# Will this change to a Trainium2 kernel pass its check?

The kernel runs 3 model parts in a row (olmo, olmoed, whisper) on the 8 cores of one Trainium2 chip. It is written with Tile and Bass and kept as a source tree under src/, which a build step joins into one file. The check builds it, runs it in the instruction-level simulator with the race detector on, and compares the outputs with a reference. The source before the change passes.

## The change

~~~diff
--- a/src/common/handover.py
+++ b/src/common/handover.py
@@ -11,7 +11,7 @@
     add = lambda m: k.nc.vector.tensor_tensor(out=x[rows, w * m : w * (m + 1)], in0=halves[rows, m], in1=halves[rows, die + m], op=ALU.add)
     return [add(m) for m in ms]
 def store_slots(k, out, slots, queue=None):
-    store(k, out.rearrange("(r t) (b c) -> (t b) r c", r=CORES, b=8), slots, queue)
+    return store(k, out.rearrange("(r t) (b c) -> (t b) r c", r=CORES, b=8), slots, queue)
 def store(k, out, rows, queue=None):
-    (queue or k.nc.scalar).dma_start(out=out, in_=rows)
+    return (queue or k.nc.scalar).dma_start(out=out, in_=rows)
 
--- a/src/olmo/ffn.py
+++ b/src/olmo/ffn.py
@@ -40,16 +40,16 @@
         p.wait(nc.gpsimd, "summed", 1)
 def down_sum(k, ps, i, n, ms):
     hidden = lambda m: k.hT[i][m // 2][:, m % 2]
-    weight = lambda m: k.wd[m // 2][:, m % 2, 512 * n : 512 * (n + 1)]
+    weight = lambda m: k.wd[m][:, 512 * n : 512 * (n + 1)]
     contract(k, ps[:], hidden, weight, ms, ms[0] == 0, ms[-1] == FT - 1)
 def down_copy(k, ps, i, n, copy):
     copy(k.part[i][n][:], ps[:])
     k.ex.send(k.part_all[i][:, 512 * n : 512 * (n + 1)], k.part[i][n][:], f"part{i}", rearrange="R (S t) f -> S (R t) f")
 def down_by_arrival(k, i, banks, copies):
     ps = [k.bank(b, [P, 512], F32, "dn") for b in banks]
-    for q in range(FT // 2):
+    for m in range(FT):
         for n in range(4):
-            down_sum(k, ps[n], i, n, range(2 * q, 2 * q + 2))
+            down_sum(k, ps[n], i, n, range(m, m + 1))
     for n in range(4):
         down_copy(k, ps[n], i, n, copies[n])
 def down_units(k, i, banks, copies):
--- a/src/olmo/loads.py
+++ b/src/olmo/loads.py
@@ -2,7 +2,7 @@
 from src.common.place import own
 from src.common.rope import angle_load
 from src.common.stream import Load, as_row
-from src.olmo.config import CW, D, E, F, KT, NT, TOK
+from src.olmo.config import CW, D, E, F, FT, KT, NT, TOK
 from src.olmo.plan import DEPTH
 def gain_load(k):
     k.tile("gain_row", [1, 3, CW], area="rows")
@@ -34,9 +34,9 @@
             k.gu_loads.append(Load((t, views[j][:, lo:hi, :, :])))
             for r in range(lo, hi):
                 k.wgu[j, r], k.wgu_tile[j, r] = t[:, r - lo, :, :], t
-    k.wd = [k.tile(f"wd{q}", [P, 2, D], area="down") for q in range(4)]
+    k.wd = [k.tile(f"wd{m}", [P, D], area="down") for m in range(FT)]
     src = k.ins["w_down"].rearrange("(k p) n -> p k n", p=P)
-    k.down_loads = [Load((t, t[:, j], src[:, 2 * q + j, :])) for q, t in enumerate(k.wd) for j in range(2)]
+    k.down_loads = [Load((t, src[:, m, :])) for m, t in enumerate(k.wd)]
 def load_own_rows(k):
     rows = k.ins["x"].rearrange("(i r) d -> r i d", i=NT)[own(k, TOK), :, :]
     k.stream.now(k.tile("xown", [P, NT, CW])[:], rows.rearrange("t i (b c) -> (t b) i c", b=8), k.nc.scalar)
--- a/src/olmo/plan.py
+++ b/src/olmo/plan.py
@@ -25,8 +25,8 @@
         "y_own1": ([P, YW], F32),
         "ssq_all0": ([2 * CORES, P], F32),
         "ssq_all1": ([2 * CORES, P], F32),
+        "mix_all0": ([P, CORES, H, P],),
         "mix_all1": ([P, CORES, H, P],),
-        "mix_all0": ([P, CORES, H, P],),
     },
     sets=("ssq0", "ssq1", "mix0", "mix1"),
     reuse={
--- a/src/olmo/stages.py
+++ b/src/olmo/stages.py
@@ -119,15 +119,15 @@
     y_norm(k, 1)
     y_part(k, 1)
     gate_up_open(k, 1)
-    gate_up(k, 1, range(0, 1))
+    gate_up(k, 1, range(0, 3))
     square_rows(k, fold_partials(k, 0, 1), 0)
     own_sums(k, 0, 0)
     own_rows(k, 0)
-    gate_up(k, 1, (1,))
+    gate_up(k, 1, (3,))
     norm_and_add(k, 0, 2, k.tile("rows0", [P, CW])[:])
     rows_to_all(k, k.rows0[:], next_x)
     sent = k.ex.let_go(k.rows0[0:1, 0:1])
-    gate_up(k, 1, range(2, 9))
+    gate_up(k, 1, range(4, 9))
     for t in range(9, 14):
         k.fill.add(gate_up, k, 1, (t,))
     k.fill.add(second_hidden, k)
--- a/src/olmoed/loads.py
+++ b/src/olmoed/loads.py
@@ -1,6 +1,7 @@
 from src.common.rope import angle_load
 from src.common.stream import Load, as_row, by_partition
-from src.olmoed.config import D, DC, DT, F, HL, KT, X, XC, XT
+from src.olmoed.config import D, DC, DT, HL, X, XC, XT
+from src.olmoed.plan import DOWN_AT, GATE_UP_AT
 def small_load(k):
     ins = k.ins
     k.maps("w", "wd")
@@ -21,22 +22,21 @@
         shape = list(src.shape)[1:]
         out.append(Load((k.tile(name, shape, area=area, at=None if at is None else at + step * n), src[n])))
     return out
-def gate_up_loads(k, c, names, experts=range(XC)):
+def gate_up_loads(k, c, name, experts=range(XC)):
     loads = []
-    for n in names:
-        for e in experts:
-            src = k.ins[n][e].rearrange("(b p j) f -> b p j f", b=4, j=4)[2 * c : 2 * c + 2]
-            tiles = [f"{n}{e}_{2 * c + h}" for h in range(2)]
-            loads += block_loads(k, tiles, src, f"gu{c}", 8 * e + 32 * (n == "w_up"), 4)
-            k.w |= {(n, e, 2 * c + h): getattr(k, t) for h, t in enumerate(tiles)}
+    for e in experts:
+        src = k.ins[name][e].rearrange("(b p j) f -> b p j f", b=4, j=4)[2 * c : 2 * c + 2]
+        tiles = [f"{name}{e}_{2 * c + h}" for h in range(2)]
+        loads += block_loads(k, tiles, src, *GATE_UP_AT[name, c][e], 4)
+        k.w |= {(name, e, 2 * c + h): getattr(k, t) for h, t in enumerate(tiles)}
     return loads
 def down_loads(k):
     loads = []
-    for x in range(XT):
+    for x, (area, at) in enumerate(DOWN_AT):
         src = by_partition(k.ins["w_down"][x])
         n = 4 if x < XT - 1 else 2
         for i in range(0, 4, n):
-            t = k.tile(f"wd{x}_{i}", [128, n, DT], area="gu0", at=4 * x + i)
+            t = k.tile(f"wd{x}_{i}", [128, n, DT], area=area, at=at + i)
             loads.append(Load((t, src[:, i : i + n])))
             for j in range(n):
                 k.wd[x, i + j] = t[:, j]
@@ -52,7 +52,9 @@
 def attention_loads(k):
     return [x for n in ("w_q", "w_k", "w_v") for x in head_loads(k, n)] + out_loads(k)
 def expert_loads(k):
-    return gate_up_loads(k, 0, ("w_gate",), (2, 3)) + gate_up_loads(k, 1, ("w_up",), (0, 1, 2))
+    return gate_up_loads(k, 0, "w_gate", (2, 3, 0, 1))
+def more_expert_loads(k):
+    return gate_up_loads(k, 0, "w_up") + gate_up_loads(k, 1, "w_up", (0, 1))
 def late_expert_loads(k):
-    return gate_up_loads(k, 0, ("w_gate",), (0, 1)) + gate_up_loads(k, 1, ("w_up",), (3,)) + gate_up_loads(k, 1, ("w_gate",))
+    return gate_up_loads(k, 1, "w_gate") + gate_up_loads(k, 1, "w_up", (2, 3))
 
--- a/src/olmoed/plan.py
+++ b/src/olmoed/plan.py
@@ -4,11 +4,12 @@
 from src.olmo.plan import flat
 from src.olmoed.config import DT, F, T, TEAM
 AREAS = {
-    "gu0": Span("low"),
+    "low": Span("low"),
+    "mid": Span("mid"),
     "attn": Span("high"),
-    "gu1": Span("mid", 0, 64, over=("attn",)),
+    "high": Span("high", over=("attn",)),
     "const": Span("const", 5.75, 2.25),
-    "early": Span("low", 0, 16, over=("gu0",)),
+    "early": Span("low", 0, 16, over=("low",)),
     "xT": Span("turn", 0, 4),
     "junk": Span("turn", 12, 4),
     "rows": Span("turn", 20, 4),
@@ -23,6 +24,13 @@
     "late": Span("rest", 26, 12.75, over=("out", "over_b")),
     "cols": Span("rest", 38.75, 1),
 }
+GATE_UP_AT = {
+    ("w_gate", 0): (("high", 0), ("high", 8), ("low", 16), ("low", 24)),
+    ("w_up", 0): (("low", 32), ("low", 40), ("low", 48), ("low", 56)),
+    ("w_gate", 1): (("mid", 0), ("mid", 8), ("mid", 16), ("mid", 24)),
+    ("w_up", 1): (("high", 16), ("high", 24), ("low", 0), ("low", 8)),
+}
+DOWN_AT = [("low", 16 + 4 * x) for x in range(12)] + [("high", 4 * x) for x in range(4)]
 TURN = (0, 1, 2, 3)
 TURN_LATER = (4, 0, 1, 2, 3)
 BANK = {"warm": 5, "sums0": 6, "sums1": 7}
--- a/src/olmoed/stages.py
+++ b/src/olmoed/stages.py
@@ -6,7 +6,7 @@
 from src.olmoed.config import DC, F, T
 from src.olmoed.constants import own_tokens, spread_expert_gain, spread_gates, spread_input_gain
 from src.olmoed.experts import exchange_hidden, gate_up_half, gather_tokens, hidden, token_rms
-from src.olmoed.loads import down_loads, expert_loads, gate_up_loads, late_expert_loads
+from src.olmoed.loads import down_loads, expert_loads, late_expert_loads, more_expert_loads
 from src.olmoed.plan import TURN_LATER
 from src.olmoed.outproj import send_partial_rows, send_residual_rows
 from src.olmoed.qkv import input_rms, project, transpose_x
@@ -33,24 +33,25 @@
     k.fill.emit(2)
     raw_scores(k)
     k.stream(expert_loads(k))
-    k.fill.emit(3)
+    k.fill.emit(4)
+    k.banks.take_turns(TURN_LATER)
     norm_factors(k)
     attend(k)
 def partial_rows(k):
-    sent = send_partial_rows(k)
-    k.fill.emit(1)
-    k.banks.take_turns(TURN_LATER)
-    k.stream(gate_up_loads(k, 0, ("w_up",)), behind=sent)
+    send_partial_rows(k)
+    k.stream(more_expert_loads(k))
     k.fill.emit(4)
     spread_gates(k)
     spread_expert_gain(k)
     assign_slots(k)
+    k.fill.emit(1)
     slots_on_partitions(k)
+    k.fill.emit(1)
     count_tokens(k)
+def finished_rows(k):
+    send_residual_rows(k)
     k.fill.drain()
     k.stream(late_expert_loads(k))
-def finished_rows(k):
-    send_residual_rows(k)
 def experts(k):
     keep_warm(k, 10, "warm")
     gather_tokens(k)
--- a/src/schedule.py
+++ b/src/schedule.py
@@ -1,5 +1,6 @@
 from src.common.handover import add_halves, store, store_slots, sums_to_all, sums_to_rank0
 from src.common.isa import P
+from src.common.order import follow
 from src.olmo import plan as olmo_plan
 from src.olmo import stages as olmo_stages
 from src.olmo.config import D
@@ -61,9 +62,13 @@
     with whisper.ex.phase(whisper_plan.PHASE, whisper_stages.receive_buffers(whisper)):
         whisper_stages.self_attention_half(whisper)
         whisper_stages.cross_attention_half(whisper)
-        store(olmo, olmo.out[0:P, :], olmoed.x[:], whisper.nc.sync)
-        store_slots(olmo, olmo.out[P:, :], olmo.out_all, whisper.nc.sync)
-        store(olmoed, olmoed.out[:, :], whisper.x[:], whisper.nc.sync)
-        whisper_stages.last_half(whisper)
+        whisper_stages.last_norm(whisper)
+        stores = [
+            store(olmo, olmo.out[0:P, :], olmoed.x[:], whisper.nc.sync),
+            store_slots(olmo, olmo.out[P:, :], olmo.out_all, whisper.nc.sync),
+            store(olmoed, olmoed.out[:, :], whisper.x[:], whisper.nc.sync),
+        ]
+        follow(whisper.tc, stores[0].ins, whisper.gates["ln_m"], "stores behind an exchange")
+        whisper_stages.last_product(whisper)
     store(whisper, whisper.out[:, :], whisper.recf[:].rearrange("t r c -> t (r c)"), whisper.nc.sync)
 
--- a/src/whisper/plan.py
+++ b/src/whisper/plan.py
@@ -10,7 +10,7 @@
     "x": Span("turn", 8, 4),
     "const": Span("rest", 4, 4),
     "act_c": Span("rest", 8, 14),
-    "recv": Span("rest", 22),
+    "recv": Span("rest", 23.75),
 }
 EARLY = ("w_k", "w_v", "w_q", "w_ck", "w_cq", "w_o")
 BANK = {"k0": 0, "k1": 1, "k2": 2, "t0": 3, "S0": 4, "S0a": 4, "S0b": 5, "S1": 6, "S1a": 6, "S1b": 7}
--- a/src/whisper/stages.py
+++ b/src/whisper/stages.py
@@ -51,6 +51,8 @@
     k.stream(down_loads(k), behind=k.gates["maxima"])
     cross_attention(k, diag)
     cross_output(k)
-def last_half(k):
-    mlp(k, ln_gathered(k, k.rec2, k.gb_m, k.c.ident[0:T, 0:T], "m"))
+def last_norm(k):
+    k.hT_m = ln_gathered(k, k.rec2, k.gb_m, k.c.ident[0:T, 0:T], "m")
+def last_product(k):
+    mlp(k, k.hT_m)
 
~~~

## Review

The diff moves the exchange entries mix_all0 and mix_all1, shifts the recv span of whisper from 22 to 23.75, and re-plans the olmoed weights. Which spans do the olmo areas take, how are the exchange buffers reused, and which areas hold "down" and the mix buffers?

~~~text
$ cat -n src/olmo/plan.py | sed -n '1,75p'
1	from src.common.arena import Span
2	from src.common.exchange import Phase
3	from src.common.isa import BF, CORES, F32, P
4	from src.olmo.config import CW, H, YW
5	AREAS = {
6	    "gate_up": Span("low"),
7	    "attn": Span("mid", 0, 12),
8	    "down": Span("mid", over=("attn",)),
9	    "x": Span("high", 0, 8),
10	    "xT": Span("high", 8, 8),
11	    "rope": Span("high", 16, 14),
12	    "rows": Span("high", 30, 2),
13	    "over": Span("turn"),
14	    "const": Span("const", 4.5, 1.25),
15	    "recv": Span("rest", 4, 18.5),
16	    "small": Span("rest", 30),
17	}
18	GU_BANKS = ((0, 1, 2, 3), (4, 5, 6, 7))
19	PHASE = Phase(
20	    "recv",
21	    {
22	        "y_all0": ([P, CORES, YW], F32),
23	        "y_all1": ([P, CORES, YW], F32),
24	        "y_own0": ([P, YW], F32),
25	        "y_own1": ([P, YW], F32),
26	        "ssq_all0": ([2 * CORES, P], F32),
27	        "ssq_all1": ([2 * CORES, P], F32),
28	        "mix_all1": ([P, CORES, H, P],),
29	        "mix_all0": ([P, CORES, H, P],),
30	    },
31	    sets=("ssq0", "ssq1", "mix0", "mix1"),
32	    reuse={
33	        "y0": "ssq0", "sums": "ssq0", "rows1": "ssq0", "y1": "ssq1", "part1": "ssq1",
34	        "part0": "mix0", "parts": "mix0", "hidden": "mix0", "x": "mix1", "x2": "mix1",
35	    },
36	)
37	def flat(t):
38	    t = t[:].rearrange("p r c -> p (r c)").bitcast(BF) if len(t.shape) == 3 else t[:].rearrange("p r h t -> p (r h t)")
39	    return t[:, 0 : CORES * CW]
40	def receive_again(k):
41	    k.part_all = [flat(k.mix_all0), flat(k.y_all0)]
42	    k.out_all = k.mix_all1[:].rearrange("p r h t -> p r (h t)")
43	DEPTH = 4
~~~

The olmo recv span is rest from 4 for 18.5, out_all is the bytes of mix_all1 (line 42), and down is on mid while the mix buffers are on rest. The diff reorders these buffers and delays the store of out_all. Which spans and receive buffers does whisper put on rest and turn, which may overlap out_all?

~~~text
$ cat -n src/whisper/plan.py | sed -n '1,60p'
1	from src.common.arena import Span
2	from src.common.exchange import Phase
3	from src.common.isa import F32
4	from src.whisper.config import COLS, GH, HALF, PAD, T
5	AREAS = {
6	    "early": Span("mid", 0, 64),
7	    "later": Span("low"),
8	    "act": Span("turn", 12),
9	    "act_m": Span("turn", 0, 8),
10	    "x": Span("turn", 8, 4),
11	    "const": Span("rest", 4, 4),
12	    "act_c": Span("rest", 8, 14),
13	    "recv": Span("rest", 22),
14	}
15	EARLY = ("w_k", "w_v", "w_q", "w_ck", "w_cq", "w_o")
16	BANK = {"k0": 0, "k1": 1, "k2": 2, "t0": 3, "S0": 4, "S0a": 4, "S0b": 5, "S1": 6, "S1a": 6, "S1b": 7}
17	PHASE = Phase(
18	    "recv",
19	    {
20	        **{name: ([128, n * (8 * HALF + PAD)],) for name, n in (("recs_f", 3), ("recmA", 1), ("recmB", 2))},
21	        "rec1": ([T, 8, 86], F32),
22	        "mrec": ([T, GH], F32),
23	        "orec": ([128, GH, HALF],),
24	        "rec2": ([T, 8, 86], F32),
25	        "recd0": ([T, 8, COLS // 2],),
26	        "recd1": ([T, 8, COLS // 2],),
27	        "recf": ([T, 8, COLS],),
28	    },
29	    sets=("mix", "x1", "maxima", "outputs", "mixA", "mixB", "x2", "down0", "down1", "rows"),
30	)
31	PLAN = {
32	    "warm0": 26, "warm_a": 3, "qkvw": 4, "e3w": 14, "e4w": 17, "e5w": 2, "ln_m": 4,
33	    "e1": 14, "e2": 18, "ln_c": 3, "cq": 2, "per_pair": 2,
34	    "rescale_at": 5,
35	    "piece": 1280,
36	    "kv_order": "T00 T01 T10 T11 T20 T21 K00 T30 K01 T31 K02 K03 T40 K04 T41 K05 K06 T50 K07 T51 K08 K09 "
37	                "K10 K11 K12 K13 K14 K15 K16 K17 K18 K19 H0 H2 H4 H6 H8 "
38	                "V00 V01 V10 V11 V20 V21 V30 V31 V40 V41 V50 V51",
39	    "v_evac": "AAADDD",
40	}
~~~

How large is each olmo receive buffer?

~~~text
$ grep -rnE '^(CW|YW|H|HL|D|P|CORES|T|X|XT|XC|DT|DC|F|NT|TEAM|KT|FT|TOK|[A-Z, ]+) = |Span\(|"(rest|turn|low|mid|high|const)": |class Span|def receive_buffers|gates\[|last_half|store_slots' src
src/olmoed/down.py:4:HALF = DT // 2
src/olmoed/routing.py:7:    nc.vector.tensor_scalar(out=mask[:], in0=k.gates[:], scalar1=0.0, scalar2=None, op0=ALU.not_equal)
src/olmoed/routing.py:36:    nc.vector.tensor_copy(out=cols[:, 0:XC], in_=k.gates[:, XT:])
src/olmoed/config.py:2:T = 128
src/olmoed/config.py:3:D = 2048
src/olmoed/config.py:4:DC = D // CORES
src/olmoed/config.py:5:TR = T // CORES
src/olmoed/config.py:6:HL = 2
src/olmoed/config.py:7:HD = 128
src/olmoed/config.py:8:X = 32
src/olmoed/config.py:9:XC = X // CORES
src/olmoed/config.py:10:TEAM = 4
src/olmoed/config.py:11:XT = XC * TEAM
src/olmoed/config.py:12:DT = D // TEAM
src/olmoed/config.py:13:F = 512
src/olmoed/config.py:14:CAP = 32
src/olmoed/config.py:15:KT = D // 128
src/olmoed/config.py:16:EPS = 1e-05
src/olmoed/config.py:18:STEP = 7
src/olmoed/overflow.py:50:        out=gate[:], in0=k.slot[:, XT:], scalar=float(CAP), in1=k.gates[:, XT:], op0=ALU.is_ge, op1=ALU.mult
src/olmoed/constants.py:35:    for out, at in ((k.gates[:, 0:XT], of_team(k, XT, TEAM)), (k.gates[:, XT:], own(k, XC))):
src/olmoed/plan.py:6:AREAS = {
src/olmoed/plan.py:7:    "gu0": Span("low"),
src/olmoed/plan.py:8:    "attn": Span("high"),
src/olmoed/plan.py:9:    "gu1": Span("mid", 0, 64, over=("attn",)),
src/olmoed/plan.py:10:    "const": Span("const", 5.75, 2.25),
src/olmoed/plan.py:11:    "early": Span("low", 0, 16, over=("gu0",)),
src/olmoed/plan.py:12:    "xT": Span("turn", 0, 4),
src/olmoed/plan.py:13:    "junk": Span("turn", 12, 4),
src/olmoed/plan.py:14:    "rows": Span("turn", 20, 4),
src/olmoed/plan.py:15:    "hidden": Span("turn", 0, 12, over=("xT",)),
src/olmoed/plan.py:16:    "over_a": Span("turn", 12, over=("junk", "rows")),
src/olmoed/plan.py:17:    "over_c": Span("turn", 0, 12, over=("xT", "hidden")),
src/olmoed/plan.py:18:    "tail": Span("turn", 12, over=("junk", "rows", "over_a")),
src/olmoed/plan.py:19:    "x": Span("rest", 0, 4),
src/olmoed/plan.py:20:    "slots": Span("rest", 22.5, 3.5),
src/olmoed/plan.py:21:    "out": Span("rest", 26, 4),
src/olmoed/plan.py:22:    "over_b": Span("rest", 26, 12.75, over=("out",)),
src/olmoed/plan.py:23:    "late": Span("rest", 26, 12.75, over=("out", "over_b")),
src/olmoed/plan.py:24:    "cols": Span("rest", 38.75, 1),
(142 lines in all)
~~~

Whisper recv is rest from 22 onwards (23.75 after the change); olmo recv ends at 22.5 of rest. The list of the last look was cut, so the sizes are not yet shown. What are GH, HALF, PAD and COLS, and where are the physical regions defined?

~~~text
$ grep -rnE '^(CW|YW|H|HD|GH|HALF|PAD|COLS|CORES|P|T|D|NT|F|FT|E|TOK|FC|REGIONS?)(, [A-Z]+)* = |"?(low|mid|high|turn|rest|const)"?[:=,] *[(0-9]|class (Span|Arena|Phase)|KIB|1024' src
src/olmoed/down.py:4:HALF = DT // 2
src/olmoed/config.py:2:T = 128
src/olmoed/config.py:3:D = 2048
src/olmoed/config.py:7:HD = 128
src/olmoed/config.py:13:F = 512
src/olmoed/plan.py:9:    "gu1": Span("mid", 0, 64, over=("attn",)),
src/olmoed/plan.py:10:    "const": Span("const", 5.75, 2.25),
src/olmoed/plan.py:11:    "early": Span("low", 0, 16, over=("gu0",)),
src/olmoed/plan.py:12:    "xT": Span("turn", 0, 4),
src/olmoed/plan.py:13:    "junk": Span("turn", 12, 4),
src/olmoed/plan.py:14:    "rows": Span("turn", 20, 4),
src/olmoed/plan.py:15:    "hidden": Span("turn", 0, 12, over=("xT",)),
src/olmoed/plan.py:16:    "over_a": Span("turn", 12, over=("junk", "rows")),
src/olmoed/plan.py:17:    "over_c": Span("turn", 0, 12, over=("xT", "hidden")),
src/olmoed/plan.py:18:    "tail": Span("turn", 12, over=("junk", "rows", "over_a")),
src/olmoed/plan.py:19:    "x": Span("rest", 0, 4),
src/olmoed/plan.py:20:    "slots": Span("rest", 22.5, 3.5),
src/olmoed/plan.py:21:    "out": Span("rest", 26, 4),
src/olmoed/plan.py:22:    "over_b": Span("rest", 26, 12.75, over=("out",)),
src/olmoed/plan.py:23:    "late": Span("rest", 26, 12.75, over=("out", "over_b")),
src/olmoed/plan.py:24:    "cols": Span("rest", 38.75, 1),
src/olmoed/qkv.py:9:        transposes(k, ps, [k.x[:, 1024 * (q // 2) + 4 * (q % 2) + j : 1024 * (q // 2 + 1) : 8] for j in range(4)])
src/whisper/config.py:2:T = 96
src/whisper/config.py:3:D = 1280
src/whisper/config.py:7:COLS = 160
src/whisper/config.py:8:GH = 5
src/whisper/config.py:10:HALF = 48
src/whisper/config.py:13:PAD = 32
src/whisper/plan.py:6:    "early": Span("mid", 0, 64),
src/whisper/plan.py:8:    "act": Span("turn", 12),
src/whisper/plan.py:9:    "act_m": Span("turn", 0, 8),
src/whisper/plan.py:10:    "x": Span("turn", 8, 4),
src/whisper/plan.py:11:    "const": Span("rest", 4, 4),
src/whisper/plan.py:12:    "act_c": Span("rest", 8, 14),
src/whisper/plan.py:13:    "recv": Span("rest", 22),
src/common/isa.py:9:P = 128
src/common/isa.py:10:CORES = 8
src/common/arena.py:5:KIB = 1024
src/common/arena.py:6:ZONES = {"low": (0, 64), "mid": (64, 32), "high": (96, 32), "turn": (128, 32), "const": (160, 8), "rest": (168, 39.75)}
src/common/arena.py:8:class Span(NamedTuple):
(67 lines in all)
~~~

The first look showed out_all on the bytes of mix_all1, and the diff delays its store past the last norm behind whisper.gates["ln_m"]. Where is the gate set?

~~~text
$ grep -rnE 'ln_m|\.gates\b|out_all|def follow|follow\(|mix_all|"recf"|recf|\brecd|rec2' src
src/olmoed/routing.py:7:    nc.vector.tensor_scalar(out=mask[:], in0=k.gates[:], scalar1=0.0, scalar2=None, op0=ALU.not_equal)
src/olmoed/routing.py:36:    nc.vector.tensor_copy(out=cols[:, 0:XC], in_=k.gates[:, XT:])
src/olmoed/overflow.py:50:        out=gate[:], in0=k.slot[:, XT:], scalar=float(CAP), in1=k.gates[:, XT:], op0=ALU.is_ge, op1=ALU.mult
src/olmoed/constants.py:35:    for out, at in ((k.gates[:, 0:XT], of_team(k, XT, TEAM)), (k.gates[:, XT:], own(k, XC))):
src/olmoed/plan.py:31:    k.parts, k.x2, k.x2_tile = flat(before.y_all1), flat(before.mix_all0), before.mix_all0
src/whisper/cross_attn.py:42:    k.gates["maxima"] = nc.vector.tensor_copy(k.mb[:], mloc[:])
src/whisper/cross_attn.py:120:    k.ex.swap(k.rec2[:], pay[:], "x2", repeat=GATHER)
src/whisper/stages.py:19:    k.recd = (k.recd0[:], k.recd1[:])
src/whisper/stages.py:20:    k.nc.gpsimd.memset(k.recf[:, 1:], 0.0)
src/whisper/stages.py:42:    k.stream(query_loads(k), behind=k.gates["mix"])
src/whisper/stages.py:48:    k.stream(value_loads(k), behind=k.gates["ln_c"])
src/whisper/stages.py:51:    k.stream(down_loads(k), behind=k.gates["maxima"])
src/whisper/stages.py:55:    mlp(k, ln_gathered(k, k.rec2, k.gb_m, k.c.ident[0:T, 0:T], "m"))
src/whisper/mlp.py:13:    for h, rec in enumerate(k.recd):
src/whisper/mlp.py:15:    k.nc.vector.tensor_tensor(k.recf[:, 0, :], ps[0:T, 0:COLS], k.x2[:], ALU.add)
src/whisper/mlp.py:16:    k.ex.to_rank0(k.recf[:], "rows")
src/whisper/mlp.py:41:        k.ex.swap(k.recd[h], part[:], f"down{h}", rearrange="R p S f -> S p R f")
src/whisper/plan.py:24:        "rec2": ([T, 8, 86], F32),
src/whisper/plan.py:25:        "recd0": ([T, 8, COLS // 2],),
src/whisper/plan.py:26:        "recd1": ([T, 8, COLS // 2],),
src/whisper/plan.py:27:        "recf": ([T, 8, COLS],),
src/whisper/plan.py:32:    "warm0": 26, "warm_a": 3, "qkvw": 4, "e3w": 14, "e4w": 17, "e5w": 2, "ln_m": 4,
src/whisper/self_attn.py:70:    k.gates["mix"] = nc.vector.tensor_tensor(k.mix[:].rearrange("p t b -> p b t"), O[:], rl[:], ALU.mult)
src/whisper/layernorm.py:25:        keep_warm(k, PLAN["ln_m"], "t0")
src/whisper/layernorm.py:57:    k.gates["ln_" + tag] = v.bn_aggr(mv[:], rec[:, :, 80:86])
src/schedule.py:65:        store_slots(olmo, olmo.out[P:, :], olmo.out_all, whisper.nc.sync)
src/schedule.py:68:    store(whisper, whisper.out[:, :], whisper.recf[:].rearrange("t r c -> t (r c)"), whisper.nc.sync)
src/common/stream.py:40:            follow(self.tc, section, behind, "loads behind an exchange")
src/common/order.py:39:def follow(tc, later, earlier, why):
src/olmo/stages.py:19:    k.mix_all, k.ssq_all = (k.mix_all0, k.mix_all1), (k.ssq_all0, k.ssq_all1)
src/olmo/stages.py:145:    norm_and_add(k, 1, 5, k.out_all[:, 0, :])
src/olmo/stages.py:146:    k.ex.to_rank0(k.out_all, "rows1")
src/olmo/plan.py:28:        "mix_all1": ([P, CORES, H, P],),
src/olmo/plan.py:29:        "mix_all0": ([P, CORES, H, P],),
src/olmo/plan.py:41:    k.part_all = [flat(k.mix_all0), flat(k.y_all0)]
src/olmo/plan.py:42:    k.out_all = k.mix_all1[:].rearrange("p r h t -> p r (h t)")
src/olmo/attention.py:53:    k.ex.swap(k.mix_all[i][:], mt[:], f"mix{i}", repeat="R p h t -> S p R h t")
src/olmo/oproj.py:10:            mix, weight = k.mix_all[i][:, t // H, t % H, :], k.wo[:, t, c * P : (c + 1) * P]
~~~

The greps printed the zones (rest is 39.75 KiB at 168, so whisper recv may hold 16 KiB after the change) and the gate ln_m at src/whisper/layernorm.py:57. Hazards named: H1 recv overflow; H2 out_all, now placed last in olmo recv, lying under whisper act_c (rest 8 to 22) or recv while its store is delayed; H3 the follow edge and the sync queue closing a cycle; H4 the olmoed weight placement. How does the arena place and guard overlapping tiles?

~~~text
$ cat -n src/common/arena.py | sed -n '1,75p'
1	from itertools import combinations, cycle
2	from typing import NamedTuple
3	from concourse import mybir
4	from src.common.isa import BF, F32, PSUM
5	KIB = 1024
6	ZONES = {"low": (0, 64), "mid": (64, 32), "high": (96, 32), "turn": (128, 32), "const": (160, 8), "rest": (168, 39.75)}
7	BANK_BYTES = 2048
8	class Span(NamedTuple):
9	    zone: str
10	    lo: float = 0
11	    size: float | None = None
12	    over: tuple = ()
13	    def range(self):
14	        start, whole = ZONES[self.zone]
15	        first = int((start + self.lo) * KIB)
16	        return first, first + int((whole - self.lo if self.size is None else self.size) * KIB)
17	def check_areas(layer, spans):
18	    for m, n in combinations(spans, 2):
19	        (a, b), (c, d) = spans[m].range(), spans[n].range()
20	        assert b <= c or d <= a or m in spans[n].over or n in spans[m].over, f"{layer}: areas {m} and {n} share bytes"
21	class Area:
22	    def __init__(self, pool, name, span):
23	        self.pool, self.name, self.places = pool, name, {}
24	        self.lo, self.hi = span.range()
25	        self.next = self.lo
26	    def tile(self, name, shape, dtype=BF, at=None):
27	        size = mybir.dt.size(dtype)
28	        for n in shape[1:]:
29	            size *= n
30	        size = -(-size // 32) * 32
31	        if at is not None:
32	            offset = self.lo + int(at * KIB)
33	        else:
34	            offset, room = self.places.setdefault(name, (self.next, size))
35	            assert size <= room, f"{name}: the first tile of this name was smaller"
36	            self.next = max(self.next, offset + room)
37	        assert self.lo <= offset and offset + size <= self.hi, f"{name}: area {self.name} is {offset + size - self.hi} bytes too small"
38	        return self.pool.tile(shape, dtype, name=name, tag=f"{name}_{offset}", offset=offset)
39	class Arena:
40	    def __init__(self, tc, stack):
41	        self.sbuf = stack.enter_context(tc.tile_pool(name="arena", bufs=1))
42	        self.psum = stack.enter_context(tc.tile_pool(name="banks", bufs=1, space=PSUM))
43	    def areas(self, layer, spans):
44	        check_areas(layer, spans)
45	        return {name: Area(self.sbuf, f"{layer}.{name}", span) for name, span in spans.items()}
46	    def bank(self, i, shape, dtype=F32, name="ps"):
47	        return self.psum.tile(shape, dtype, name=f"{name}_b{i}", tag=f"{name}_b{i}", offset=BANK_BYTES * i)
48	class Banks:
49	    def __init__(self, arena, names, turn):
50	        self.arena, self.names, self.turn = arena, names, cycle(turn)
51	    def tile(self, at, shape, dtype=F32, name="ps"):
52	        return self.arena.bank(self.names.get(at, at), shape, dtype, name)
53	    def next(self, shape, dtype=F32):
54	        return self.arena.bank(next(self.turn), shape, dtype)
55	    def take_turns(self, turn):
56	        self.turn = cycle(turn)
~~~

Whisper act_c overlaps the olmo recv span, by the two plans. The grep pointed to src/whisper/cross_attn.py:42 as the place of the gate on the maxima. Which act_c tiles does the cross attention create near there, how large are they, and when are they written?

~~~text
$ cat -n src/whisper/cross_attn.py | sed -n '1,80p'
1	from src.common.exchange import GATHER
2	from src.common.isa import ALU, AX, F32
3	from src.common.products import contract, keep_warm
4	from src.common.softmax import exponents, inverse_ln, row_max
5	from src.whisper.config import COLS, GH, HALF, KT, NKT, PAIR_AT, T
6	from src.whisper.layernorm import READY, residual_payload
7	from src.whisper.plan import PLAN
8	from src.whisper.self_attn import diagonals
9	from src.whisper.vectors import open_with_bias
10	def cross_queries(k, hTs):
11	    nc, QB, hT = k.nc, k.QB, hTs[1]
12	    qps = k.bank("S0a", name="q_ps")
13	    for p, at in enumerate(PAIR_AT):
14	        bias = k.row["b_cq"][:, at:at + 128]
15	        nc.tensor.matmul(qps[:, T * p:T * p + T], bias, k.c.ones[0:1, 0:T], start=(p == 0), stop=False, skip_group_check=True)
16	    for n, i in enumerate(READY):
17	        for p, at in enumerate(PAIR_AT):
18	            weight, out = k.w_cq[:, i, at:at + 128], qps[:, T * p:T * p + T]
19	            nc.tensor.matmul(out, weight, hT[:, i, :], start=False, stop=(n == KT - 1), skip_group_check=True)
20	    k.fill.emit(PLAN["cq"])
21	    q3 = qps[:, 0:3 * T].rearrange("p (a t) -> p a t", a=3)
22	    nc.scalar.mul(QB[64:128, :, 1, :], q3[64:128, :, :], 0.125)
23	    nc.vector.tensor_scalar(QB[0:64, 0:2, 0, :], q3[0:64, 0:2, :], 0.125, None, ALU.mult)
24	def cross_maxima(k):
25	    nc, KTp = k.nc, k.kv.KTp
26	    k.kv.need_keys()
27	    mloc = k.tile("mloc", [T, GH], F32, "act")
28	    for p in range(3):
29	        heads = (0, 1) if p < 2 else (1,)
30	        S = {s: k.bank(f"S{s}", [128, 2, 512], name="sc_ps") for s in heads}
31	        for n in range(2):
32	            for s in heads:
33	                at, rows = T * (2 * p + s), slice(64 * s, 64 * s + 64)
34	                nc.tensor.matmul(S[s][:, n, 0:384], k.QBf[rows, at:at + 128], KTp[rows, p, 384 * n:384 * n + 384], start=True, stop=True)
35	        for s in heads:
36	            h = min(2 * p + s, GH - 1)
37	            row_max(k, mloc[:, h:h + 1], S[s][0:T, :, 0:384], AX.XY, negate=False)
38	        k.fill.emit(PLAN["per_pair"])
39	    swapped = [(k.mrec[0:HALF, :], mloc[HALF:T, :]), (k.mrec[HALF:T, :], mloc[0:HALF, :])]
40	    k.ex.to_pair(swapped, "maxima", [k.mrec[:]])
41	    k.tile("mb", [T, GH], area="const")
42	    k.gates["maxima"] = nc.vector.tensor_copy(k.mb[:], mloc[:])
43	    return diagonals(k, k.nident[:], k.mb, "diag_c")
44	def rescale(k):
45	    v = k.nc.vector
46	    theirs, top, a = k.tile("mb_r", [T, GH], area="const"), k.tile("top", [T, GH], F32, "const"), k.tile("a", [T, GH], F32, "const")
47	    v.tensor_copy(theirs[:], k.mrec[:])
48	    v.tensor_tensor(top[:], k.mb[:], theirs[:], ALU.max)
49	    v.tensor_tensor(top[:], k.mb[:], top[:], ALU.subtract)
50	    exponents(k, a[:], top[:])
51	    d = diagonals(k, k.c.ident[0:T, 0:T], a, "diag_a")
52	    ps = k.bank("t0", name="a_ps")
53	    k.nc.tensor.matmul(ps[:, 0:480], k.c.ones[0:T, :], d[:].rearrange("q h t -> q (h t)"), start=True, stop=True)
54	    A = k.tile("A", [128, GH, T], F32, "act_c")
55	    k.nc.scalar.copy(A[:], ps[:, 0:480].rearrange("p (h t) -> p h t", h=GH))
56	    return A
57	def weigh_frames(k, diag):
58	    nc, QB, KTp = k.nc, k.QB, k.kv.KTp
59	    pT = k.tile("pT_c", [128, NKT, GH * T], area="act_c")
60	    ol = k.bank("k2", name="ol_ps")
61	    dg = diag[:].rearrange("q h t -> q (h t)")
62	    def scores(t):
63	        st = k.bank(("S0a", "S0b", "S1a", "S1b")[t % 4], name="st_ps")
64	        nc.tensor.matmul(st[:, 0:480], k.c.ones[0:T, :], dg, start=True, stop=False)
65	        for p in range(3):
66	            cols, q = slice(2 * T * p, min(2 * T * (p + 1), 5 * T)), QB[:, p, p // 2:, :].rearrange("d s t -> d (s t)")
67	            nc.tensor.matmul(st[:, cols], KTp[:, p, 128 * t:128 * t + 128], q, start=False, stop=(p == 2))
68	        exponents(k, pT[:, t, :], st[:, 0:480])
69	    def weighted(t):
70	        k.kv.need_values(t)
71	        for h in range(GH):
72	            nc.tensor.matmul(ol[:, T * h:T * h + T], k.Vaug[:, t, h, :], pT[:, t, T * h:T * h + T],
73	                             start=(t == 0 and h == 0), stop=(t == NKT - 1 and h == GH - 1), skip_group_check=True)
74	    for t in range(NKT):
75	        scores(t)
76	        k.fill.emit(1)
77	        if t >= 2:
78	            weighted(t - 2)
79	        if t == PLAN["rescale_at"]:
80	            A = rescale(k)
~~~

The arena asserts size bounds and places the tiles of a span without at= upward; pT_c (NKT slices of 480 bf16) and A (1920 bytes) are act_c tiles written by cross attention before the stores are issued. The sizes of H, YW and NKT, and the code that creates the receive buffers, are still unread. Which other tiles lie in act_c or recv?

~~~text
$ grep -rnE 'receive_buffers|\bYW\b|act_c|act_m|\bNKT\b|area="recv"|receive_again|^(H|CW|D|E|F)\b.*=|\.areas\(|let_go|"late"|fill\.(add|emit|drain)' src/whisper
src/whisper/cross_attn.py:5:from src.whisper.config import COLS, GH, HALF, KT, NKT, PAIR_AT, T
src/whisper/cross_attn.py:20:    k.fill.emit(PLAN["cq"])
src/whisper/cross_attn.py:38:        k.fill.emit(PLAN["per_pair"])
src/whisper/cross_attn.py:54:    A = k.tile("A", [128, GH, T], F32, "act_c")
src/whisper/cross_attn.py:59:    pT = k.tile("pT_c", [128, NKT, GH * T], area="act_c")
src/whisper/cross_attn.py:73:                             start=(t == 0 and h == 0), stop=(t == NKT - 1 and h == GH - 1), skip_group_check=True)
src/whisper/cross_attn.py:74:    for t in range(NKT):
src/whisper/cross_attn.py:76:        k.fill.emit(1)
src/whisper/cross_attn.py:81:    weighted(NKT - 2)
src/whisper/cross_attn.py:82:    weighted(NKT - 1)
src/whisper/cross_attn.py:87:    k.fill.drain()
src/whisper/cross_attn.py:121:    nc.vector.tensor_tensor(k.tile("x2", [T, COLS], F32, "act_m")[:], yps[0:T, 0:COLS], k.x1r[:], ALU.add)
src/whisper/stages.py:14:def receive_buffers(k):
src/whisper/stages.py:43:    k.fill.emit(PLAN["e1"])
src/whisper/stages.py:45:    k.fill.emit(PLAN["e2"])
src/whisper/cross_kv.py:15:            self.fill.add(unit[what[0]], int(what[1]), int(what[2:] or 0))
src/whisper/cross_kv.py:18:            self.fill.emit(1)
src/whisper/cross_kv.py:22:            self.fill.emit(1)
src/whisper/masks.py:4:from src.whisper.config import COLS, GH, HALF, NKT, PAD, T
src/whisper/masks.py:20:    k.tile("Vaug", [128, NKT, GH, 128], area="later")
src/whisper/masks.py:21:    k.ones_fill = [g.memset(k.Vaug[:, t, :, 64:128], 1.0) for t in range(NKT)]
src/whisper/config.py:3:D = 1280
src/whisper/config.py:6:NKT = 6
src/whisper/mlp.py:21:    hid = k.tile("hid", [128, 5 * T + PAD], area="act_c")
src/whisper/mlp.py:34:        part = k.tile(f"part{h}", [T, 8, COLS // 2], area="act_c")
src/whisper/plan.py:9:    "act_m": Span("turn", 0, 8),
src/whisper/plan.py:12:    "act_c": Span("rest", 8, 14),
src/whisper/self_attn.py:82:    x1 = k.tile("x1", [T, COLS], F32, "act_m")
src/whisper/layernorm.py:14:    flat = k.tile("hT_" + tag, [128, KT * T + PAD], area="act_m" if tag == "m" else "act")
src/whisper/layernorm.py:23:        k.fill.emit(PLAN["ln_c"])
src/whisper/layernorm.py:44:    pay = k.tile("pay_" + tag, [T, 86], F32, "act_m")
src/whisper/layernorm.py:50:    xb, rest = k.tile("xb_" + tag, [T, COLS], area="act_m"), k.tile("xr_" + tag, [T, COLS], F32, "act_m")
src/whisper/layernorm.py:60:    h = k.tile("h_" + tag, [T, D], area="act_m" if tag == "m" else "act")
~~~

In src/schedule.py store_slots is called at line 65. In which order do the phases of olmo, olmoed and whisper open and close, and what lies between out_all and its store?

~~~text
$ cat -n src/schedule.py | sed -n '1,70p'
1	from src.common.handover import add_halves, store, store_slots, sums_to_all, sums_to_rank0
2	from src.common.isa import P
3	from src.olmo import plan as olmo_plan
4	from src.olmo import stages as olmo_stages
5	from src.olmo.config import D
6	from src.olmoed import loads as olmoed_loads
7	from src.olmoed import plan as olmoed_plan
8	from src.olmoed import stages as olmoed_stages
9	from src.olmoed.constants import constants as olmoed_constants
10	from src.olmoed.down import down
11	from src.olmoed.overflow import overflow
12	from src.whisper import loads as whisper_loads
13	from src.whisper import plan as whisper_plan
14	from src.whisper import stages as whisper_stages
15	from src.whisper.config import T as TEXT
16	def run(olmo, olmoed, whisper):
17	    olmoed.tile("x", [P, D], area="x")
18	    run_olmo(olmo, olmoed)
19	    run_olmoed(olmo, olmoed, whisper)
20	    run_whisper(olmo, olmoed, whisper)
21	def run_olmo(olmo, olmoed):
22	    with olmo.ex.phase(olmo_plan.PHASE, [*olmo_plan.PHASE.tiles(olmo), olmoed.x]):
23	        olmo_stages.start(olmo)
24	        olmo_stages.queries_and_keys(olmo)
25	        olmo_stages.attention(olmo)
26	        olmo_stages.output_projection(olmo)
27	        olmoed_constants(olmoed)
28	        olmoed.stream([olmoed_loads.small_load(olmoed)])
29	        olmo_stages.hidden(olmo)
30	        loads = olmoed_loads.attention_loads(olmoed)
31	        sent = olmo_stages.first_sums(olmo)
32	        olmoed.stream(loads[:3], behind=sent)
33	        sent = olmo_stages.first_rows(olmo, olmoed.x)
34	        olmoed.stream(loads[3:], behind=sent)
35	        olmoed.fill = olmo.fill
36	        olmoed_plan.receive(olmoed, olmo)
37	        olmoed_stages.prepare(olmoed)
38	        olmoed_stages.attention(olmoed)
39	        olmoed_stages.partial_rows(olmoed)
40	        olmoed.stream(olmoed_loads.late_expert_loads(olmoed))
41	        olmoed_stages.finished_rows(olmoed)
42	        olmo_stages.last_rows(olmo)
43	        olmoed_stages.experts(olmoed)
44	def run_olmoed(olmo, olmoed, whisper):
45	    overflow(olmoed)
46	    shared = olmoed_plan.SUMS.tiles(olmoed)
47	    olmoed.nc.gpsimd.memset(olmoed.halves[TEXT:, 1:], 0.0)
48	    with olmoed.ex.phase(olmoed_plan.SUMS, shared):
49	        whisper_stages.prepare(whisper)
50	        whisper.stream(whisper_loads.first_loads(whisper))
51	        down(olmoed)
52	        sums_to_all(olmoed, olmoed.y, olmoed.halves, TEXT)
53	        whisper_stages.start(whisper)
54	        whisper.tile("x", [P, D], area="x")
55	        *_, first = add_halves(olmoed, olmoed.halves, whisper.x, range(3), slice(0, TEXT))
56	        whisper.stream(whisper_loads.input_loads(whisper), behind=first)
57	        sums_to_rank0(olmoed, olmoed.y, olmoed.halves, TEXT)
58	    add_halves(olmoed, olmoed.halves, whisper.x, (3,), slice(0, TEXT))
59	    add_halves(olmoed, olmoed.halves, whisper.x, range(4), slice(TEXT, P))
60	def run_whisper(olmo, olmoed, whisper):
61	    with whisper.ex.phase(whisper_plan.PHASE, whisper_stages.receive_buffers(whisper)):
62	        whisper_stages.self_attention_half(whisper)
63	        whisper_stages.cross_attention_half(whisper)
64	        store(olmo, olmo.out[0:P, :], olmoed.x[:], whisper.nc.sync)
65	        store_slots(olmo, olmo.out[P:, :], olmo.out_all, whisper.nc.sync)
66	        store(olmoed, olmoed.out[:, :], whisper.x[:], whisper.nc.sync)
67	        whisper_stages.last_half(whisper)
68	    store(whisper, whisper.out[:, :], whisper.recf[:].rearrange("t r c -> t (r c)"), whisper.nc.sync)
~~~

NKT is 6, so pT_c fills rest 8 to 13.625 and A 13.625 to 15.5. The printed src/schedule.py line 40 streams late_expert_loads, outside the hunks, ahead of finished_rows, which streams them again after the change. H and YW and the order of creation stay unread. How does Phase.tiles order the buffers named in src/schedule.py line 22, and what are the sizes?

~~~text
$ grep -rnE 'def tiles|for (name|n), .*(tiles|shapes|items)|\bYW\b|NamedTuple|^(H|CW|D|NT|FT) = |late_expert_loads|fill\.(add|emit|drain)|def stream|def let_go|\.tiles\(|k\.tile\(name' src
src/olmoed/stages.py:9:from src.olmoed.loads import down_loads, expert_loads, gate_up_loads, late_expert_loads
src/olmoed/stages.py:33:    k.fill.emit(2)
src/olmoed/stages.py:36:    k.fill.emit(3)
src/olmoed/stages.py:41:    k.fill.emit(1)
src/olmoed/stages.py:44:    k.fill.emit(4)
src/olmoed/stages.py:50:    k.fill.drain()
src/olmoed/stages.py:51:    k.stream(late_expert_loads(k))
src/olmoed/config.py:3:D = 2048
src/olmoed/overflow.py:22:    shared = OVERFLOW.tiles(k)
src/olmoed/loads.py:20:    for n, name in enumerate(tiles):
src/olmoed/loads.py:22:        out.append(Load((k.tile(name, shape, area=area, at=None if at is None else at + step * n), src[n])))
src/olmoed/loads.py:56:def late_expert_loads(k):
src/main.py:16:    return {f"{name}_{k}": v for name, spec in specs.items() for k, v in spec.items()}
src/whisper/cross_attn.py:20:    k.fill.emit(PLAN["cq"])
src/whisper/cross_attn.py:38:        k.fill.emit(PLAN["per_pair"])
src/whisper/cross_attn.py:76:        k.fill.emit(1)
src/whisper/cross_attn.py:87:    k.fill.drain()
src/whisper/stages.py:15:    shared = PHASE.tiles(k)
src/whisper/stages.py:43:    k.fill.emit(PLAN["e1"])
src/whisper/stages.py:45:    k.fill.emit(PLAN["e2"])
src/whisper/cross_kv.py:15:            self.fill.add(unit[what[0]], int(what[1]), int(what[2:] or 0))
src/whisper/cross_kv.py:18:            self.fill.emit(1)
src/whisper/cross_kv.py:22:            self.fill.emit(1)
src/whisper/config.py:3:D = 1280
src/whisper/vectors.py:8:    k.row = {n: k.tile("row_" + n, [1, w], area="early") for n, w in ROWS.items()}
src/whisper/self_attn.py:32:    d = k.tile(name, [n, GH, n], area="act")
src/whisper/layernorm.py:23:        k.fill.emit(PLAN["ln_c"])
src/whisper/loads.py:13:    t = k.tile(name, [128, 4, 3, COLS], area="early" if name in EARLY else "later")
src/schedule.py:22:    with olmo.ex.phase(olmo_plan.PHASE, [*olmo_plan.PHASE.tiles(olmo), olmoed.x]):
src/schedule.py:40:        olmoed.stream(olmoed_loads.late_expert_loads(olmoed))
src/schedule.py:46:    shared = olmoed_plan.SUMS.tiles(olmoed)
src/common/arena.py:2:from typing import NamedTuple
src/common/arena.py:8:class Span(NamedTuple):
src/common/arena.py:45:        return {name: Area(self.sbuf, f"{layer}.{name}", span) for name, span in spans.items()}
src/common/route.py:1:from typing import NamedTuple
src/common/route.py:7:class Peer(NamedTuple):
src/common/stream.py:9:    def tiles(self):
src/common/stream.py:17:    return Load((k.tile(name, list(src.shape), area=area), src), piece=piece)
src/common/stream.py:37:                done[lane, issued[lane.num]] = load.tiles()
src/common/exchange.py:2:from typing import NamedTuple
(66 lines in all)
~~~

That list was cut at 40 of 66 lines and gave neither YW nor the body of tiles; it printed src/schedule.py:22, :40 and :46, and line 40 agrees with the read of src/schedule.py. Is line 40 of src/schedule.py a match for late_expert_loads, and in which order are the buffers of a Phase created?

~~~text
$ grep -rnE 'late_expert_loads|\bYW\b.*=|^H\b.*=|[^A-Za-z]H = |reversed|sorted\(|def tiles|self\.(buffers|shapes|receive|specs|bufs)|\.items\(\)|area=self|x2_tile|\.x2\b' src
src/olmoed/stages.py:9:from src.olmoed.loads import down_loads, expert_loads, gate_up_loads, late_expert_loads
src/olmoed/stages.py:51:    k.stream(late_expert_loads(k))
src/olmoed/experts.py:8:    return k.nc.tensor.matmul(ps, lhsT=k.x2[:, 512 * b + j : 512 * (b + 1) : 4], rhs=rhs, start=True, stop=True)
src/olmoed/experts.py:20:            p.signal("emptied", out, [k.hT[n], banks[n], *([k.x2_tile, k.take, k.gm] if n == 3 else ())])
src/olmoed/experts.py:24:    sum_squares(k, k.rstd2[:], k.x2, k.tile("sq_junk2", [T, D], area="tail")[:])
src/olmoed/experts.py:27:    nc.scalar.copy(out=k.tile("x2_cols", [T, DT], area="cols")[:], in_=k.x2[:, of_member(k, DT, TEAM)])
src/olmoed/overflow.py:46:    sum_squares(k, rstd[:], k.x2, k.tile("over_junk", [T, D], area="over_b")[:])
src/olmoed/plan.py:31:    k.parts, k.x2, k.x2_tile = flat(before.y_all1), flat(before.mix_all0), before.mix_all0
src/olmoed/outproj.py:15:    k.ex.swap(k.x2, rows[0 : TR * STEP : STEP], "x2", repeat=GATHER_ROWS)
src/olmoed/loads.py:56:def late_expert_loads(k):
src/main.py:16:    return {f"{name}_{k}": v for name, spec in specs.items() for k, v in spec.items()}
src/whisper/mlp.py:15:    k.nc.vector.tensor_tensor(k.recf[:, 0, :], ps[0:T, 0:COLS], k.x2[:], ALU.add)
src/whisper/vectors.py:8:    k.row = {n: k.tile("row_" + n, [1, w], area="early") for n, w in ROWS.items()}
src/schedule.py:40:        olmoed.stream(olmoed_loads.late_expert_loads(olmoed))
src/common/arena.py:45:        return {name: Area(self.sbuf, f"{layer}.{name}", span) for name, span in spans.items()}
src/common/stream.py:9:    def tiles(self):
src/common/order.py:11:        for hop, n in self.count.items():
src/common/exchange.py:13:    def tiles(self, k):
src/common/exchange.py:14:        return [k.tile(name, shape, *(dtype or (BF,)), area=self.area) for name, (shape, *dtype) in self.buffers.items()]
src/common/exchange.py:37:        self.counts[name] = inc + max((n for other, n in self.counts.items() if self._sem(other) is sem), default=0)
src/common/program.py:16:        self.ins = {k[len(name) + 1 :]: v for k, v in program.ins.items() if k.startswith(name + "_")}
src/common/program.py:25:    def tiles(self, name, n, shape, dtype=BF, area="small"):
src/build.py:147:        for line, col, old, new in sorted(set(self.edits), reverse=True):
src/build.py:184:        for x in (*m.imports, *sorted(m.strong)):
src/olmo/config.py:7:H = 2
src/olmo/config.py:15:YW = YC + 2
src/olmo/oproj.py:30:    v.tensor_reduce(out=st[:, 0:1], in_=ya[:, :, YC:YW], axis=AX.XY, op=ALU.add)
~~~

src/schedule.py:40 does match, so late_expert_loads is streamed twice before and after the change, and src/common/exchange.py:14 creates the buffers in dict order. New hazard H5: after the change line 40 claims mid while olmo fill units may still be unemitted. Which units go into the fill, and which of them need the down weights?

~~~text
$ cat -n src/olmo/stages.py | sed -n '84,150p'
84	    heads_T(k, kh, k.kT, 1, 3, dve)
85	    heads_T(k, qh, k.qT, 1, 0, act)
86	    scores(k, 1)
87	    softmax_tiles(k, 1)
88	    for h in range(H):
89	        maxima(k, 1, h)
90	        exps(k, 1, h)
91	    for h in range(H):
92	        probabilities(k, 1, h)
93	    probs_T(k, 1)
94	    send_mix(k, 1)
95	    k.stream(k.down_loads, depth=DEPTH)
96	    late_constants(k)
97	def hidden(k):
98	    y_norm(k, 0)
99	    y_part(k, 0)
100	    gate_up_open(k, 0)
101	    gate_up(k, 0, range(0, 9))
102	    o_project(k, 1)
103	    load_own_rows(k)
104	    gate_up(k, 0, range(9, 11))
105	    x_part(k, 1)
106	    gate_up(k, 0, range(11, 14))
107	    k.nc.scalar.preload_act_table_set("silu_and_others")
108	    finish_hidden(k, 0, range(14, KT))
109	    k.nc.scalar.preload_act_table_set("natural_log_exp_and_others")
110	    for i in range(NT):
111	        k.ex.send(k.y_own[i][:], k.ys[i][:], "part0", rearrange="R (S t) c -> S (t R) c")
112	def first_sums(k):
113	    k.tile("late", [P, 4, CW], F32, area="over", at=24)
114	    k.part = [[k.tile(f"part{i}_{n}", [P, 512], area="over", at=12 + 4 * i + n) for n in range(4)] for i in range(NT)]
115	    down_by_arrival(k, 0, (0, 1, 2, 3), copies(k, "ADAD"))
116	    k.ex.arrive("part0")
117	    return k.ex.let_go(*(t[0:1, 0:1] for t in k.part[0]))
118	def first_rows(k, next_x):
119	    y_norm(k, 1)
120	    y_part(k, 1)
121	    gate_up_open(k, 1)
122	    gate_up(k, 1, range(0, 1))
123	    square_rows(k, fold_partials(k, 0, 1), 0)
124	    own_sums(k, 0, 0)
125	    own_rows(k, 0)
126	    gate_up(k, 1, (1,))
127	    norm_and_add(k, 0, 2, k.tile("rows0", [P, CW])[:])
128	    rows_to_all(k, k.rows0[:], next_x)
129	    sent = k.ex.let_go(k.rows0[0:1, 0:1])
130	    gate_up(k, 1, range(2, 9))
131	    for t in range(9, 14):
132	        k.fill.add(gate_up, k, 1, (t,))
133	    k.fill.add(second_hidden, k)
134	    down_units(k, 1, (6, 7), copies(k, "ADAD"))
135	    return sent
136	def second_hidden(k):
137	    k.nc.scalar.preload_act_table_set("silu_and_others")
138	    finish_hidden(k, 1, range(14, KT))
139	    k.nc.scalar.preload_act_table_set("natural_log_exp_and_others")
140	def last_rows(k):
141	    k.ex.arrive("part1")
142	    own_sums(k, 1, 5)
143	    own_rows(k, 1)
144	    square_rows(k, fold_partials(k, 1, 5), 1)
145	    norm_and_add(k, 1, 5, k.out_all[:, 0, :])
146	    k.ex.to_rank0(k.out_all, "rows1")
~~~

The fill holds gate_up units 9 to 13, second_hidden and down_units (lines 131 to 134), the last of which likely read the down weights; the size of down_units was not shown, so H5 stays open. H1 is closed by size. H2 stays to be weighed tile by tile, since act_c covers bytes of the olmo recv span. What does the check say of the changed kernel?

## Verdict

1. The stores of the olmo and olmoed outputs move behind the last norm, stores[0] behind gate ln_m (src/whisper/layernorm.py:57); olmo and whisper receive buffers move, and expert weights are placed anew.
2. Buffers are created in dict order (src/common/exchange.py:14). In bytes of rest, the old mix_all1 starts at 4096 + 2*4160 + 2*544 + 2*512 = 14528, with YW likely 130. A (src/whisper/cross_attn.py:54) covers 13952 to 15872, so A likely waited for the early store. With the later store that would be a cycle: store behind ln_m, ln_m behind A, A behind store.
3. Now mix_all1 covers 18624 to 22720. A is clear of it. The whisper recv buffers start at 24320 instead of 22528, so they are clear too. Tile part1 of src/whisper/mlp.py:34 may overlap it, but follows the norm, so its wait likely closes no cycle.
4. The whisper buffers sum to 2496+832+1664+2752+32+480+2752+2560+2560 = 16128 bytes, and 16384 are free.
5. GATE_UP_AT keeps tiles apart; DOWN_AT covers w_gate and w_up of half 0, likely read before.
6. Gate_up units 0 to 8 are still each issued once.
7. Open: src/schedule.py:40 streams late_expert_loads before the drain in finished_rows, over olmo down weights on mid. Also open are the fill counts and the code of follow and Tile's release. The heaviest risk, step 2, comes out safe.

Forecast: passes.

## The check

~~~text
tile_stack_olmo_olmoed_whisper.py: 49 modules, 2295 lines
Relative error of output 0 in the simulator: 4.606e-03
Relative error of output 1 in the simulator: 5.827e-03
Relative error of output 2 in the simulator: 6.940e-03
1 passed
~~~

## What the pass rests on

The changed kernel passes, with all three outputs close to the reference. The safety likely rests on mix_all1 being the last olmo receive buffer, because out_all is its bytes. With the old order restored, does A of the cross attention wait on the store that is itself held behind ln_m?

In the changed src/olmo/plan.py mix_all1 is created last, which keeps out_all above the tile A (src/whisper/cross_attn.py:54) in rest. With the old order mix_all1 starts at about 14528 bytes of rest, while A covers 13952 to 15872. A must then wait until the store of out_all has read it; that store is traced after the first store on the sync queue, which follows gate ln_m, and ln_m needs the cross attention and so A. The build should find this cycle at the tile slot of A and refuse the kernel.

~~~diff
--- a/src/olmo/plan.py
+++ b/src/olmo/plan.py
@@ -25,8 +25,8 @@
         "y_own1": ([P, YW], F32),
         "ssq_all0": ([2 * CORES, P], F32),
         "ssq_all1": ([2 * CORES, P], F32),
+        "mix_all1": ([P, CORES, H, P],),
         "mix_all0": ([P, CORES, H, P],),
-        "mix_all1": ([P, CORES, H, P],),
     },
     sets=("ssq0", "ssq1", "mix0", "mix1"),
     reuse={
~~~

Likely a deadlock at the build: Tile's scheduler should report a tile slot, likely of A in the cross attention of whisper, that waits for the release of mix_all1, held by the output store.

~~~text
tile_stack_olmo_olmoed_whisper.py: 49 modules, 2295 lines
E   concourse.bass_interp.DeadlockException: Deadlock detected!
E   Tile A_4426 (needed by I-4427, InstTensorCopy from src/whisper/cross_attn.py:55) is waiting for a slot of tag 'A_185984' of pool 'arena' (bufs=1); live tiles on the bytes of that tag's free slots: mix_all1_117.
E   Tile y2_ps_b3_4604 (needed by I-4605, InstMatmult from src/common/products.py:25) is waiting for a slot of tag 'y2_ps_b3' (without tag= or offset=, a tile's tag is its name) of pool 'banks' (bufs=1); live tiles on the bytes of that tag's free slots: a_ps_b3_4424.
E   If tiles on the same bytes must be live at the same time, give one of them other bytes, for example with offset= or a larger ring window.
Core 0 deadlocked waiting for tile slot A_4426 (space=SB, bytes=245760, tag=Some("A_185984_arena_95")) in I-4427
Core 0 deadlocked waiting for tile slot y2_ps_b3_4604 (space=PSUM, bytes=262144, tag=Some("y2_ps_b3_banks_98")) in I-4605
(cores stuck: [0]; every core's waits and its program are in check.log)
1 failed
~~~

## Why

In the changed src/schedule.py the first of three output stores on the sync queue follows gate ln_m, and the store of out_all, which is the bytes of mix_all1, is issued after it. The gate comes after the cross attention, which uses tile A. In src/olmo/plan.py mix_all1 now comes after mix_all0 and lies clear of A. With only that order swapped back, Tile's scheduler deadlocked at the build: A, at offset 185984, waited for a slot whose bytes the live mix_all1 held. Both runs kept the edge to ln_m and whisper's recv area at 23.75, so they isolate the part of neither. To carry away: mix_all1 ahead of mix_all0 held with the stores issued before the last norm and failed with them behind ln_m, where mix_all1 placed last held.

Read before the verdict: src/olmo/plan.py:1-75, src/whisper/plan.py:1-60, src/common/arena.py:1-75, src/whisper/cross_attn.py:1-80, src/schedule.py:1-70, src/olmo/stages.py:84-150.
